# Will this change to a Trainium2 kernel pass its check?

The kernel runs 3 model parts in a row (beit, qwen317, starcoder3) on the 8 cores of one Trainium2 chip. It is written with Tile and Bass and kept as a source tree under src/, which a build step joins into one file. The check builds it, runs it in the instruction-level simulator with the race detector on, and compares the outputs with a reference. The source before the change passes.

## The change

~~~diff
--- a/src/schedule.py
+++ b/src/schedule.py
@@ -159,11 +159,7 @@
     b_mlp.activate(k, 4, n, before)
     at = mlp_down(k, at, 2, 4, n, 2)
     b_mlp.send(k, 12, (0, 1, 2), [at.w - 1])
-    norm.table(k)
-    at = q_tok.enter_sum(k, at, 1, 11)
-    warm(k, at.n, 2)
-    at = q_tok.enter_finish(k, at, 1, 14)
-    return at, done
+    return q_tok.enter_sum(k, at, 1, 11), done
 def qwen_mlp(k, at, attention_done):
     nc, s, t = k.nc, k.s, k.t
     nc.sync.wait_ge(*attention_done)
@@ -176,12 +172,11 @@
         for i in range(2):
             for h in range(2):
                 q_mlp.block(k, w + i, w, m, i, h, 13 + m)
+                if m == i == h == 0:
+                    norm.table(k)
+                    at = q_tok.enter_finish(k, at, 1, 14)
         at = at._replace(w=w + 2)
         ups.append(w + 1)
-        if m == 0:
-            at = b_mlp.leave(k, at, (12,), (0, 1, 2))
-            at = rows(k, at, t.by[:], t.brows[:], (s.nd, at.dve), (by_act, by_dve))
-            publish(k, 19, k.y[0], t.brows[:], (at.n - 2, at.n - 1))
     for part in (2, 3):
         stream.issue(k, star.loads(k, part, ((s.pw, 2 * at.w), (s.got[18], 16))))
     nc.gpsimd.wait_ge(s.sent[12], 16)
@@ -191,14 +186,19 @@
     nc.gpsimd.wait_ge(s.pw, 2 * at.w)
     exchange.grant(k, 1)
     norm.table(k)
-    for m in range(2):
-        warm(k, at.n, 5)
+    at = b_mlp.leave(k, at, (12,), (0, 1, 2))
+    at = rows(k, at, t.by[:], t.brows[:], (s.nd, at.dve), (by_act, by_act))
+    y0 = (at.n - 2, at.n - 1)
+    for m in range(2):
+        warm(k, at.n, 3)
         n = at.n
         at = s_tok.arrive_sum(k, q_tok.leave(k, at, m, 15 + m), m, n)
         warm(k, at.n, 3)
         at = s_tok.arrive_center(k, at, m)
         warm(k, at.n, 3)
         at = s_tok.arrive_finish(k, at, m, 17 + m)
+    nc.gpsimd.wait_ge(s.got[18], 16)
+    publish(k, 19, k.y[0], t.brows[:], y0)
     at = rows(k, at, t.qy[:], t.qrows[:32, :2048], (s.fn[n % 4], n // 4 + 1), (by_act, by_act))
     for n in (at.n - 4, at.n - 3):
         nc.scalar.wait_ge(s.fn[n % 4], n // 4 + 1)
~~~

## Review

The diff moves norm.table, q_tok.enter_finish, b_mlp.leave, rows and publish inside src/schedule.py and changes one argument of rows from by_dve to by_act. What do the lines around the three hunks of src/schedule.py issue before and after the moved calls?

~~~text
$ cat -n src/schedule.py | sed -n '145,224p'
145	        at = q_attn.score(k, at, m, n)
146	        warm(k, at.n, 6)
147	        at = q_attn.mix(k, at, m, u + 2 * m)
148	        warm(k, at.n, 2)
149	        if m == 0:
150	            for eng in (nc.scalar, nc.vector):
151	                for x in (5, 6):
152	                    eng.wait_ge(s.sent[x], 16)
153	        at = q_attn.project(k, at, m, at.n - 1, 10 + m)
154	    done, n = (s.pw, 2 * at.w), at.n
155	    at = b_mlp.up(k, at, 2, 4)
156	    at = q_tok.enter_sum(k, at, 0, 10)
157	    warm(k, at.n, 2)
158	    at = q_tok.enter_finish(k, at, 0, 13)
159	    b_mlp.activate(k, 4, n, before)
160	    at = mlp_down(k, at, 2, 4, n, 2)
161	    b_mlp.send(k, 12, (0, 1, 2), [at.w - 1])
162	    norm.table(k)
163	    at = q_tok.enter_sum(k, at, 1, 11)
164	    warm(k, at.n, 2)
165	    at = q_tok.enter_finish(k, at, 1, 14)
166	    return at, done
167	def qwen_mlp(k, at, attention_done):
168	    nc, s, t = k.nc, k.s, k.t
169	    nc.sync.wait_ge(*attention_done)
170	    stream.issue(k, qwen.loads(k, 4, (s.got[14], 16)))
171	    stream.issue(k, star.loads(k, 0, ()))
172	    stream.issue(k, star.loads(k, 1, ()))
173	    ups = []
174	    for m in range(2):
175	        w = at.w
176	        for i in range(2):
177	            for h in range(2):
178	                q_mlp.block(k, w + i, w, m, i, h, 13 + m)
179	        at = at._replace(w=w + 2)
180	        ups.append(w + 1)
181	        if m == 0:
182	            at = b_mlp.leave(k, at, (12,), (0, 1, 2))
183	            at = rows(k, at, t.by[:], t.brows[:], (s.nd, at.dve), (by_act, by_dve))
184	            publish(k, 19, k.y[0], t.brows[:], (at.n - 2, at.n - 1))
185	    for part in (2, 3):
186	        stream.issue(k, star.loads(k, part, ((s.pw, 2 * at.w), (s.got[18], 16))))
187	    nc.gpsimd.wait_ge(s.sent[12], 16)
188	    for m in range(2):
189	        at = q_mlp.down(k, at, m, ups[m], 10 + m)
190	        q_attn.send(k, 15 + m, m, (at.w - 2, at.w - 1))
191	    nc.gpsimd.wait_ge(s.pw, 2 * at.w)
192	    exchange.grant(k, 1)
193	    norm.table(k)
194	    for m in range(2):
195	        warm(k, at.n, 5)
196	        n = at.n
197	        at = s_tok.arrive_sum(k, q_tok.leave(k, at, m, 15 + m), m, n)
198	        warm(k, at.n, 3)
199	        at = s_tok.arrive_center(k, at, m)
200	        warm(k, at.n, 3)
201	        at = s_tok.arrive_finish(k, at, m, 17 + m)
202	    at = rows(k, at, t.qy[:], t.qrows[:32, :2048], (s.fn[n % 4], n // 4 + 1), (by_act, by_act))
203	    for n in (at.n - 4, at.n - 3):
204	        nc.scalar.wait_ge(s.fn[n % 4], n // 4 + 1)
205	    nc.scalar.copy(t.qrows[:32, 2048:], t.qrows[:32, :1024]).then_inc(s.res2, 1)
206	    return at, range(at.n - 4, at.n)
207	def publish(k, x, y, out, ends):
208	    for n in ends:
209	        k.nc.gpsimd.wait_ge(k.s.fn[n % 4], n // 4 + 1)
210	    exchange.gather_rows(k, x, y[:, :].rearrange("(m r p) f -> m r p f", p=16, r=8), out)
211	def star_mlp(k, at, y1):
212	    nc, s, t = k.nc, k.s, k.t
213	    w = at.w
214	    for m in range(2):
215	        for h in range(2):
216	            s_mlp.block(k, w + m, m, h, 17 + m)
217	    at = at._replace(w=w + 2)
218	    for eng in (nc.scalar, nc.vector):
219	        for x in (15, 16):
220	            eng.wait_ge(s.sent[x], 16)
221	    nc.gpsimd.wait_ge(s.credit[1], 16)
222	    landed(k, nc.tensor, "sbias")
223	    nc.tensor.wait_ge(s.res2, 1)
224	    for m in range(2):
~~~

The lines show that the change lets q_mlp.block run before q_tok.enter_finish with 14, and moves b_mlp.leave behind both q_mlp.down passes. Where are enter_finish, leave and the tokens code named by q_tok defined? The printed lines of the schedule name q_tok without a path, so src/qwen317/tokens.py is not yet certain.

~~~text
$ cat -n src/qwen317/tokens.py | sed -n '1,75p'
1	from src.common import exchange, norm
2	from src.common.matmul import fold
3	from src.common.types import OP
4	from src.qwen317.plan import vec
5	def arrive(k, at, x, y):
6	    nc, s, t = k.nc, k.s, k.t
7	    at = norm.rms_finish(k, at, y, None, 1024, 0, t.qzs[:])
8	    nc.gpsimd.wait_ge(s.nd, at.dve)
9	    exchange.gather(k, x, spread(t.qz[:]), t.qzs[:].rearrange("p (m t) c -> p m (t c)", t=16))
10	    nc.vector.tensor_copy(t.qx[:].rearrange("p t (h j) -> p t h j", h=2), y.unsqueeze(2).to_broadcast([128, 32, 2, 8])).then_inc(s.nd, 1)
11	    return at._replace(dve=at.dve + 1)
12	def enter_sum(k, at, m, x):
13	    nc, s, t, n = k.nc, k.s, k.t, at.n
14	    own = slice(16 * m, 16 * m + 16)
15	    nc.tensor.wait_ge(s.got[x], 16)
16	    sums = fold(k, n, [t.qgot[:, m, :]], 16)
17	    nc.vector.wait_ge(s.nd, at.dve)
18	    nc.vector.wait_ge(s.pn, n + 1)
19	    nc.vector.tensor_tensor(t.qx[:, own, :], t.qx[:, own, :], sums, op=OP.add).then_inc(s.fn[n % 4], 1)
20	    nc.vector.wait_ge(s.fn[n % 4], n // 4 + 1)
21	    return norm.rms_sum(k, at._replace(n=n + 1), t.qx[:, own, :])
22	def enter_finish(k, at, m, x):
23	    nc, s, t = k.nc, k.s, k.t
24	    own = slice(16 * m, 16 * m + 16)
25	    at = norm.rms_finish(k, at, t.qx[:, own, :], vec(k, "qwen317_g_m"), 2048, 0, t.qhs[:, own, :])
26	    nc.gpsimd.wait_ge(s.nd, at.dve)
27	    exchange.gather(k, x, spread(t.qhall[:])[:, m:m + 1], t.qhs[:, own, :].rearrange("p (m t) c -> p m (t c)", t=16))
28	    return at
29	def leave(k, at, m, x_in):
30	    nc, s, t, n = k.nc, k.s, k.t, at.n
31	    own = slice(16 * m, 16 * m + 16)
32	    nc.tensor.wait_ge(s.got[x_in], 16)
33	    sums = fold(k, n, [t.qgot[:, m, :]], 16)
34	    nc.vector.wait_ge(s.pn, n + 1)
35	    nc.vector.tensor_tensor(t.qy[:, own, :], t.qx[:, own, :], sums, op=OP.add).then_inc(s.fn[n % 4], 1)
36	    nc.vector.wait_ge(s.fn[n % 4], n // 4 + 1)
37	    return at._replace(n=n + 1)
38	def spread(hall):
39	    return hall.rearrange("p (m r t) c -> p m r (t c)", r=8, t=16)
~~~

tokens.py lines 12-28 answer the question on q_tok: enter_sum takes PSUM position n and waits nd; enter_finish has gpsimd wait nd before exchange.gather of t.qhs with 14 into t.qhall. Where do the definitions of rms_sum, rms_finish, table, warm, fold, rows, by_act, by_dve, leave, block and gather lie, and who uses t.by and t.brows?

~~~text
$ grep -rnE 'def (rms_sum|rms_finish|table|warm|fold|rows|by_act|by_dve|leave|block|down|gather|gather_rows|grant|landed|arrive_\w+)\b|t\.by\b|t\.brows\b|\bby_act =|\bby_dve =|import .*b_mlp|as b_mlp|as q_mlp' src
src/starcoder3/tokens.py:7:def arrive_sum(k, at, m, n):
src/starcoder3/tokens.py:15:def arrive_center(k, at, m):
src/starcoder3/tokens.py:17:def arrive_finish(k, at, m, x):
src/starcoder3/tokens.py:24:def leave(k, at, m, i, x_in, x_out):
src/starcoder3/mlp.py:8:def block(k, w, m, h, x):
src/starcoder3/mlp.py:24:def down(k, at, m, i, turned, x):
src/qwen317/tokens.py:29:def leave(k, at, m, x_in):
src/qwen317/mlp.py:7:def block(k, w, w_gate, m, i, h, x, between=None):
src/qwen317/mlp.py:26:def down(k, at, m, made, sent):
src/schedule.py:2:from src.beit import attention as b_attn, mlp as b_mlp, plan as beit, qkv as b_qkv, residual as b_res
src/schedule.py:10:from src.qwen317 import attention as q_attn, mlp as q_mlp, plan as qwen, qkv as q_qkv, tables, tokens as q_tok
src/schedule.py:110:    y = t.by[:, 48:, :]
src/schedule.py:183:            at = rows(k, at, t.by[:], t.brows[:], (s.nd, at.dve), (by_act, by_dve))
src/schedule.py:184:            publish(k, 19, k.y[0], t.brows[:], (at.n - 2, at.n - 1))
src/common/norm.py:4:def table(k):
src/common/norm.py:6:def block(tile, t, c):
src/common/norm.py:51:def rms_sum(k, at, x):
src/common/norm.py:60:def rms_finish(k, at, x, g, d, eps, out):
src/common/warm.py:2:def warm(k, n, count):
src/common/stream.py:14:def landed(k, eng, *names):
src/common/evac.py:1:def by_act(k, out, bank, full, free):
src/common/evac.py:4:def by_dve(k, out, bank, full, free):
src/common/rows.py:2:def rows(k, at, y, out, ready, copies):
src/common/matmul.py:19:def fold(k, n, parts, chunks):
src/common/exchange.py:4:def gather(k, x, out, in_):
src/common/exchange.py:7:def gather_rows(k, x, out, in_):
src/common/exchange.py:13:def grant(k, c):
src/beit/mlp.py:46:def down(k, at, m, i, turned, sent):
src/beit/mlp.py:61:def leave(k, at, x_in, tiles):
src/beit/mlp.py:66:    return residual.add(k, at._replace(n=n + 1), n, sums, "ls_m", o.start, o.stop, t.by[:, o, :])
~~~

The grep put block at src/qwen317/mlp.py line 7, down at line 26, rows at src/common/rows.py line 2 and b_mlp.leave at src/beit/mlp.py line 61. The diff puts enter_finish after the first q_mlp.block. Does block wait, on the tensor engine or another, for the gather 14 or 13 that enter_finish issues, and which nd, pw or pn counts does it use?

~~~text
$ cat -n src/qwen317/mlp.py | sed -n '1,60p'
1	from src.common.arena import narrow16, wide
2	from src.common.evac import by_act, by_dve
3	from src.common.matmul import accumulate, accumulate_begin, flip
4	from src.common.stream import landed
5	from src.common.types import AF, OP
6	from src.qwen317.plan import part
7	def block(k, w, w_gate, m, i, h, x, between=None):
8	    nc, s, t = k.nc, k.s, k.t
9	    bank, cols = wide(k, w)[:, 512 * h:512 * h + 384], slice(384 * h, 384 * h + 384)
10	    if h == 0:
11	        nc.tensor.wait_ge(s.got[x], 16)
12	        landed(k, nc.tensor, *(("qwgate",), ("qwup0", "qwup1"))[i])
13	        nc.tensor.wait_ge(s.fw[w % 2], 2 * (w // 2))
14	    left, right = lambda j: t.qhall[:, m * 128:m * 128 + 128, j], lambda j: t.qgu_w[:, i, j, cols]
15	    if between is not None:
16	        accumulate_begin(k, bank, left, right, 8)
17	        between()
18	    accumulate(k, bank, left, right, 16, first=8 * (between is not None)).then_inc(s.pw, 1)
19	    if i == 0:
20	        nc.scalar.wait_ge(s.pw, 2 * w + 1 + h)
21	        nc.scalar.activation(t.qact[:, m, cols], bank, AF.Silu).then_inc(s.fw[w % 2], 1)
22	    else:
23	        nc.vector.wait_ge(s.fw[w_gate % 2], 2 * (w_gate // 2) + 2)
24	        nc.vector.wait_ge(s.pw, 2 * w + 1 + h)
25	        nc.vector.tensor_tensor(t.qhr[:, m, cols], t.qact[:, m, cols], bank, op=OP.mult).then_inc(s.fw[w % 2], 1)
26	def down(k, at, m, made, sent):
27	    nc, s, t, n = k.nc, k.s, k.t, at.n
28	    nc.tensor.wait_ge(s.fw[made % 2], 2 * (made // 2) + 2)
29	    flip(k, n, t.qhr[:, m, :], 6)
30	    by_dve(k, t.qhidt[:, m, :], narrow16(k, n)[:, :768], (s.pn, n + 1), s.fn[n % 4])
31	    landed(k, nc.tensor, "qdown")
32	    nc.tensor.wait_ge(s.fn[n % 4], n // 4 + 1)
33	    nc.scalar.wait_ge(s.sent[sent], 16)
34	    nc.vector.wait_ge(s.sent[sent], 16)
35	    for i in range(2):
36	        w = at.w + i
37	        nc.tensor.wait_ge(s.fw[w % 2], 2 * (w // 2))
38	        for h in range(2):
39	            cols, half = slice(1024 * i + 512 * h, 1024 * i + 512 * h + 512), slice(512 * h, 512 * h + 512)
40	            accumulate(k, wide(k, w)[:, half], lambda c: t.qhidt[:, m, c * 128:c * 128 + 128], lambda c: t.qdown_w[:, c, cols], 6).then_inc(s.pw, 1)
41	            (by_act if h else by_dve)(k, part(k, m)[:, cols], wide(k, w)[:, half], (s.pw, 2 * w + 1 + h), s.fw[w % 2])
42	    return at._replace(n=n + 1, w=at.w + 2)
~~~

mlp.py lines 10-13 answer that block has the tensor engine wait got[x] and fw, and with i 0 the scalar engine applies Silu at line 21. down has tensor wait fw of made at line 28 before flip. For the moved norm.table and rms_finish: which engines, activation tables, nd counts and scratch tiles do norm.py's rms_sum and rms_finish use?

~~~text
$ cat -n src/common/norm.py | sed -n '1,80p'
1	from src.common.arena import narrow
2	from src.common.types import AF, AX, OP
3	from src.common.vectors import long, wide
4	def table(k):
5	    k.nc.scalar.preload_act_table_set("natural_log_exp_and_others")
6	def block(tile, t, c):
7	    return tile[:, :t * c].rearrange("p (t c) -> p t c", c=c)
8	def across(k, n, step, t):
9	    nc, s = k.nc, k.s
10	    nc.tensor.wait_ge(s.fn[n % 4], n // 4)
11	    nc.tensor.wait_ge(s.nd, step)
12	    nc.tensor.matmul(narrow(k, n)[:, :t], k.t.ones[:], k.t.nsum[:, :t], start=True, stop=True).then_inc(s.pn, 1)
13	def rstd(k, at, n, t, d, eps):
14	    nc, s = k.nc, k.s
15	    r = k.t.nrstd[:, :t]
16	    nc.scalar.wait_ge(s.pn, n + 1)
17	    nc.scalar.activation(r, narrow(k, n)[:, :t], AF.Ln, bias=k.t.eps[:, eps:eps + 1], scale=1.0 / d).then_inc(s.fn[n % 4], 1)
18	    nc.scalar.wait_ge(s.fn[n % 4], n // 4 + 1)
19	    nc.scalar.activation(r, r, AF.Exp, scale=-0.5).then_inc(s.na, 1)
20	def ln_sum(k, at, x):
21	    nc, s = k.nc, k.s
22	    nc.vector.wait_ge(s.nd, at.dve)
23	    nc.vector.tensor_reduce(k.t.nsum[:, :x.shape[1]], x, axis=AX.X, op=OP.add).then_inc(s.nd, 1)
24	    return at._replace(dve=at.dve + 1)
25	def ln_center(k, at, x, d):
26	    nc, s, n, q = k.nc, k.s, at.n, at.dve
27	    _, t, c = x.shape
28	    cent, sq = block(k.t.nx, t, c), block(k.t.nsq, t, c)
29	    across(k, n, q, t)
30	    nc.vector.wait_ge(s.pn, n + 1)
31	    nc.vector.scalar_tensor_tensor(cent, wide(narrow(k, n)[:, :t], c), -1.0 / d, x, op0=OP.mult, op1=OP.add).then_inc(s.fn[n % 4], 1)
32	    nc.vector.wait_ge(s.fn[n % 4], n // 4 + 1)
33	    nc.vector.tensor_tensor(sq, cent, cent, op=OP.mult).then_inc(s.nd, 1)
34	    nc.vector.wait_ge(s.nd, q + 1)
35	    nc.vector.tensor_reduce(k.t.nsum[:, :t], sq, axis=AX.X, op=OP.add).then_inc(s.nd, 1)
36	    return at._replace(n=n + 1, dve=q + 2)
37	def ln_finish(k, at, g, b, d, eps, out):
38	    nc, s, n, q = k.nc, k.s, at.n, at.dve
39	    _, t, c = out.shape
40	    cent, sq = block(k.t.nx, t, c), block(k.t.nsq, t, c)
41	    across(k, n, q, t)
42	    nc.vector.wait_ge(s.nd, q)
43	    nc.vector.tensor_tensor(sq, cent, long(g, t), op=OP.mult).then_inc(s.nd, 1)
44	    rstd(k, at, n, t, d, eps)
45	    nc.vector.wait_ge(s.na, at.norm + 1)
46	    nc.vector.wait_ge(s.nd, q + 1)
47	    nc.vector.tensor_tensor(sq, sq, wide(k.t.nrstd[:, :t], c), op=OP.mult).then_inc(s.nd, 1)
48	    nc.vector.wait_ge(s.nd, q + 2)
49	    nc.vector.tensor_tensor(out, sq, long(b, t), op=OP.add).then_inc(s.nd, 1)
50	    return at._replace(n=n + 1, norm=at.norm + 1, dve=q + 3)
51	def rms_sum(k, at, x):
52	    nc, s, q = k.nc, k.s, at.dve
53	    _, t, c = x.shape
54	    sq = block(k.t.nsq, t, c)
55	    nc.vector.wait_ge(s.nd, q)
56	    nc.vector.tensor_tensor(sq, x, x, op=OP.mult).then_inc(s.nd, 1)
57	    nc.vector.wait_ge(s.nd, q + 1)
58	    nc.vector.tensor_reduce(k.t.nsum[:, :t], sq, axis=AX.X, op=OP.add).then_inc(s.nd, 1)
59	    return at._replace(dve=q + 2)
60	def rms_finish(k, at, x, g, d, eps, out):
61	    nc, s, n, q = k.nc, k.s, at.n, at.dve
62	    _, t, c = x.shape
63	    across(k, n, q, t)
64	    if g is not None:
65	        xg = block(k.t.nx, t, c)
66	        nc.vector.tensor_tensor(xg, x, long(g, t), op=OP.mult).then_inc(s.nd, 1)
67	        x, q = xg, q + 1
68	    rstd(k, at, n, t, d, eps)
69	    nc.vector.wait_ge(s.na, at.norm + 1)
70	    nc.vector.wait_ge(s.nd, q)
71	    nc.vector.tensor_tensor(out, x, wide(k.t.nrstd[:, :t], c), op=OP.mult).then_inc(s.nd, 1)
72	    return at._replace(n=n + 1, norm=at.norm + 1, dve=q + 1)
~~~

The change reorders rows and sets its evacuators to by_act twice; the grep put rows at src/common/rows.py line 2. For the readiness pair s.nd with at.dve and the two copies: which engine waits, which fn slots and PSUM position do they consume, and how large is the output that both copies write?

~~~text
$ cat -n src/common/rows.py | sed -n '1,30p'
1	from src.common.arena import narrow
2	def rows(k, at, y, out, ready, copies):
3	    nc, s = k.nc, k.s
4	    _, t, c = y.shape
5	    nc.tensor.wait_ge(*ready)
6	    for i in range(c // 4):
7	        n, h, half = at.n + i, i // 2, i % 2
8	        nc.tensor.wait_ge(s.fn[n % 4], n // 4)
9	        for j in range(8):
10	            last = nc.tensor.matmul(narrow(k, n)[:t, j::8], y[:, :, h * 8 + j], k.t.ident[:, 64 * half:64 * half + 64], start=True, stop=True)
11	        last.then_inc(s.pn, 1)
12	        copies[i % 2](k, out[:, i * 512:i * 512 + 512], narrow(k, n)[:t, :], (s.pn, n + 1), s.fn[n % 4])
13	    return at._replace(n=at.n + c // 4)
~~~

norm.py lines 8-19 and 60-72 answer that rms_finish, with across and rstd, waits nd, na and pn; the matmul of across reads nsum, while nx is written and read by vector. rows.py lines 5-13 show tensor wait the pair passed as ready (nd for t.by), then fn per position, with the two copies taken in turn. The moved leave, rows and publish now follow grant and down. Where are brows, by, bgot, qgot, qhs, qhall and sgot placed in SBUF, and with whom do they share bytes?

~~~text
$ grep -rnE '"?(brows|by|b?got|bland|qgot|sgot|qgot|qact|qhr|qhs|qhall|qrows|nsum|nx|nsq|qhidt|qy|qx)"?( ?[:,=]| ?\()|grant|credit|\bbgot|\bqgot|\bsgot' src
src/starcoder3/tokens.py:34:                nc.tensor.matmul(bank, t.sel[:], t.sgot[:, m, cols], start=False, stop=True).then_inc(s.pw, 1)
src/starcoder3/mlp.py:35:    exchange.scatter(k, x, t.sgot[:, m:m + 1, piece], t.spart[:, m:m + 1, piece])
src/starcoder3/plan.py:18:    *stack(Q + 73_728, 7, 7, ("sgot", [128, 2, 3072], BF)),
src/starcoder3/plan.py:21:UNDER_OUT = ("qact", "qhr", "qhidt", "bqkv_w", "bo_w", "bup_w", "bdown_w", "sup1_w")
src/qwen317/tokens.py:16:    sums = fold(k, n, [t.qgot[:, m, :]], 16)
src/qwen317/tokens.py:33:    sums = fold(k, n, [t.qgot[:, m, :]], 16)
src/qwen317/plan.py:9:    *stack(4_096, 0, 9, ("qvec", [128, 80], BF), ("qvecf", [128, 80], F32), ("qms", [128, 2, 3], F32), ("qy", [128, 32, 16], BF)),
src/qwen317/plan.py:17:    *stack(A + 62_720, 5, 9, ("qrows", [33, 3072], BF)),
src/qwen317/plan.py:19:    *stack(A + 42_752, 4, 5, ("qhall", [128, 256, 16], BF)),
src/qwen317/plan.py:20:    *stack(A + 50_944, 2, 5, ("qhs", [128, 32, 16], BF), ("qzs", [128, 32, 8], BF)),
src/qwen317/plan.py:21:    *stack(A + 52_480, 2, 6, ("qx", [128, 32, 16], F32)),
src/qwen317/plan.py:22:    *stack(A + 16_384, 3, 6, ("qgot", [128, 2, 2048], BF)),
src/qwen317/plan.py:25:    *stack(arena.BEIT_W, 5, 5, ("qact", [128, 2, 768], F32), ("qhr", [128, 2, 768], BF), ("qhidt", [128, 2, 768], BF)),
src/qwen317/attention.py:60:    exchange.scatter(k, x, k.t.qgot[:, m:m + 1, :], part(k, m)[:].unsqueeze(1))
src/schedule.py:43:        nc.gpsimd.wait_ge(s.credit_sent[c], 16)
src/schedule.py:75:    exchange.grant(k, 0)
src/schedule.py:76:    nc.gpsimd.wait_ge(s.credit[0], 16)
src/schedule.py:192:    exchange.grant(k, 1)
src/schedule.py:221:    nc.gpsimd.wait_ge(s.credit[1], 16)
src/common/norm.py:28:    cent, sq = block(k.t.nx, t, c), block(k.t.nsq, t, c)
src/common/norm.py:40:    cent, sq = block(k.t.nx, t, c), block(k.t.nsq, t, c)
src/common/norm.py:54:    sq = block(k.t.nsq, t, c)
src/common/norm.py:65:        xg = block(k.t.nx, t, c)
src/common/exchange.py:13:def grant(k, c):
src/common/exchange.py:14:    return k.nc.gpsimd.remote_sem_update_broadcast(remote_sem=k.s.credit[c], local_sem=k.s.credit_sent[c])
src/common/sems.py:20:        got=many("got", EXCHANGES), sent=many("sent", EXCHANGES),
src/common/sems.py:21:        credit=many("credit", 6), credit_sent=many("credit_sent", 6),
src/beit/mlp.py:15:    sums = fold(k, n, [tiles_of(k, "bgot", (m,))[:, 0, :] for m in tiles], 8)
src/beit/mlp.py:60:    exchange.scatter(k, x, tiles_of(k, "bgot", tiles), tiles_of(k, "bpart", tiles))
src/beit/mlp.py:65:    sums = fold(k, n, [tiles_of(k, "bgot", (m,))[:, 0, :] for m in tiles], 8)
src/beit/plan.py:9:           ("mx", [128, 4], F32), ("rs", [128, 4], F32), ("nsum", [128, 48], F32), ("nrstd", [128, 48], F32),
src/beit/plan.py:14:    *stack(arena.ACTS, 1, 5, ("bgot_r", [128, 3, 1024], BF)),
src/beit/plan.py:15:    *stack(arena.ACTS + 6_144, 1, 2, ("bgot_l", [128, 2, 1024], BF)),
src/beit/plan.py:27:    *stack(arena.ACTS + 56_064, 1, 7, ("nx", [128, 512], F32), ("nsq", [128, 512], F32)),
src/beit/plan.py:28:    *stack(16_384, 2, 9, ("by", [128, 80, 8], BF)),
src/beit/plan.py:29:    *stack(arena.ACTS + 60_160, 5, 9, ("brows", [80, 1024], BF)),
src/beit/attention.py:51:    exchange.scatter(k, x, tiles_of(k, "bgot", tiles), tiles_of(k, "bpart", tiles))
~~~

The placements printed bgot_r at arena.ACTS with range 1 to 5, brows at arena.ACTS plus 60,160 with range 5 to 9, qgot at A plus 16,384 with range 3 to 6, and sgot at Q plus 73,728 with 7. From these, which tiles whose range reaches 5 or beyond share bytes with brows or bgot_r, and do star tiles start inside range 5?

~~~text
$ grep -rnE 'stack\(.*, [0-9], [5-9],|^(A|Q|ACTS|BEIT_W|STAR|W|S|B|[A-Z_]+) = |def stack|\bPHASES?\b|k\.stage|enter\(' src
src/main.py:2:ALL = ("core_a", "core_b", "hbm")
src/starcoder3/tokens.py:15:def arrive_center(k, at, m):
src/starcoder3/tokens.py:16:    return norm.ln_center(k, at, k.t.sx[:, 16 * m:16 * m + 16, :], 3072)
src/starcoder3/config.py:1:TILES = 2
src/starcoder3/config.py:3:EPS = 1
src/starcoder3/plan.py:6:ROWS = [
src/starcoder3/plan.py:7:    *stack(14_848, 0, 9, ("srow", [1, 768], BF)),
src/starcoder3/plan.py:8:    *stack(6_144, 0, 9, ("pick", [33, 32], BF)),
src/starcoder3/plan.py:9:    *stack(Q, 4, 7, ("sup0_w", [128, 16, 768], BF)),
src/starcoder3/plan.py:10:    *stack(arena.BEIT_W + 12_288, 5, 7, ("sup1_w", [128, 8, 768], BF)),
src/starcoder3/plan.py:11:    *stack(Q + 36_864, 6, 7, ("sdown_w", [128, 6, 3072], BF)),
src/starcoder3/plan.py:12:    *stack(A + 10_240, 5, 6, ("shall0", [128, 128, 24], BF)),
src/starcoder3/plan.py:13:    *stack(A + 24_576, 5, 7, ("shall1", [128, 128, 24], BF)),
src/starcoder3/plan.py:14:    *stack(A + 37_376, 5, 7, ("sx", [128, 32, 24], F32), ("shs", [128, 32, 24], BF)),
src/starcoder3/plan.py:15:    *stack(Q + 86_016, 6, 7, ("shr", [128, 2, 768], BF)),
src/starcoder3/plan.py:16:    *stack(A, 7, 7, ("spart", [128, 2, 3072], BF), ("shidt", [128, 2, 768], BF)),
src/starcoder3/plan.py:17:    *stack(A + 42_752, 7, 7, ("srows", [16, 6, 1024], BF)),
src/starcoder3/plan.py:18:    *stack(Q + 73_728, 7, 7, ("sgot", [128, 2, 3072], BF)),
src/starcoder3/plan.py:19:    *stack(arena.BEIT_W, 7, 7, *((f"sout{i}", [128, 1024], BF) for i in range(6))),
src/starcoder3/plan.py:21:UNDER_OUT = ("qact", "qhr", "qhidt", "bqkv_w", "bo_w", "bup_w", "bdown_w", "sup1_w")
src/qwen317/config.py:1:TILES = 2
src/qwen317/config.py:4:SCALE = 0.088388348
src/qwen317/config.py:5:EPS = 0
src/qwen317/plan.py:5:VECTORS = ("qwen317_g_a", "qwen317_g_m", "starcoder3_g_m", "starcoder3_b_m")
src/qwen317/plan.py:6:STARTS = (0, 16, 32, 56, 80)
src/qwen317/plan.py:7:A = arena.ACTS
src/qwen317/plan.py:8:ROWS = [
src/qwen317/plan.py:9:    *stack(4_096, 0, 9, ("qvec", [128, 80], BF), ("qvecf", [128, 80], F32), ("qms", [128, 2, 3], F32), ("qy", [128, 32, 16], BF)),
src/qwen317/plan.py:11:    *stack(arena.QWEN_W + 24_576, 0, 5, ("qgu_w", [128, 2, 16, 768], BF)),
src/qwen317/plan.py:12:    *stack(arena.QWEN_W + 73_728, 4, 5, ("qdown_w", [128, 6, 2048], BF)),
src/qwen317/plan.py:17:    *stack(A + 62_720, 5, 9, ("qrows", [33, 3072], BF)),
src/qwen317/plan.py:19:    *stack(A + 42_752, 4, 5, ("qhall", [128, 256, 16], BF)),
src/qwen317/plan.py:20:    *stack(A + 50_944, 2, 5, ("qhs", [128, 32, 16], BF), ("qzs", [128, 32, 8], BF)),
src/qwen317/plan.py:21:    *stack(A + 52_480, 2, 6, ("qx", [128, 32, 16], F32)),
src/qwen317/plan.py:22:    *stack(A + 16_384, 3, 6, ("qgot", [128, 2, 2048], BF)),
src/qwen317/plan.py:23:    *stack(A + 30_720, 3, 6, ("qpart0", [128, 2048], BF)),
src/qwen317/plan.py:24:    *stack(A + 6_144, 3, 6, ("qpart1", [128, 2048], BF)),
src/qwen317/plan.py:25:    *stack(arena.BEIT_W, 5, 5, ("qact", [128, 2, 768], F32), ("qhr", [128, 2, 768], BF), ("qhidt", [128, 2, 768], BF)),
src/schedule.py:88:    at = b_mlp.enter_center(k, at, last)
src/schedule.py:96:    at = b_mlp.enter_center(k, at, rest)
(70 lines in all)
~~~

The grep gave shall0 at A plus 10,240, range 5 to 6, shall1 at A plus 24,576, sx at A plus 37,376, all beginning in range 5; its list stopped at 40 of 70 and lacked the beit rows and the value of ACTS. Which beit tiles at arena.ACTS offsets, residual ones included, share bytes with shall0, shall1, sx or shs through range 5?

~~~text
$ cat -n src/beit/plan.py | sed -n '1,55p'
1	from concourse import bass
2	from src.common import arena
3	from src.common.arena import stack
4	from src.common.stream import by_features, by_rows
5	from src.common.types import BF, F32
6	VECTORS = ("g_a", "b_a", "b_o", "ls_a", "g_m", "b_m", "b_down", "ls_m")
7	ROWS = [
8	    *stack(1_920, 0, 9, ("bvec", [128, 64], BF), ("bvecf", [128, 64], F32), ("lsbo", [128, 8], F32), ("lsbd", [128, 8], F32),
9	           ("mx", [128, 4], F32), ("rs", [128, 4], F32), ("nsum", [128, 48], F32), ("nrstd", [128, 48], F32),
10	           ("bst", [128, 2, 2, 6], F32), ("bmv", [128, 5, 2], F32), ("brs", [128, 5], F32), ("brow", [1, 512], BF)),
11	    *stack(arena.BEIT_W, 0, 1, ("bqkv_w", [128, 3, 8, 128], BF), ("bo_w", [128, 1024], BF)),
12	    *stack(arena.BEIT_W + 8_192, 0, 4, ("bup_w", [128, 8, 512], BF), ("bdown_w", [128, 4, 1024], BF)),
13	    *stack(arena.ACTS, 0, 0, ("bx", [128, 5, 1024], BF), ("bh0", [128, 8, 640], BF), ("bxn", [128, 2, 1024], BF)),
14	    *stack(arena.ACTS, 1, 5, ("bgot_r", [128, 3, 1024], BF)),
15	    *stack(arena.ACTS + 6_144, 1, 2, ("bgot_l", [128, 2, 1024], BF)),
16	    *stack(arena.ACTS + 10_240, 1, 4, ("bhall_r", [128, 384, 8], BF)),
17	    *stack(arena.ACTS + 16_384, 1, 2, ("bhall_l", [128, 256, 8], BF)),
18	    *stack(arena.ACTS + 20_480, 1, 1, ("bpts", [128, 2, 640], BF), ("bmix", [128, 128], BF)),
19	    *stack(arena.ACTS + 24_576, 0, 4, ("bpart_r", [128, 3, 1024], BF)),
20	    *stack(arena.ACTS + 30_720, 0, 2, ("bpart_l", [128, 2, 1024], BF)),
21	    *stack(arena.ACTS + 34_816, 0, 5, ("bxt", [128, 80, 8], F32)),
22	    *stack(arena.ACTS + 37_376, 0, 4, ("bhs", [128, 80, 8], BF)),
23	    *stack(arena.ACTS + 38_656, 0, 1, ("bqkv", [128, 5, 384], BF), ("bqkt", [128, 3, 640], BF), ("bpos", [128, 2, 1152], BF), ("bp", [128, 2, 2, 640], BF)),
24	    *stack(arena.ACTS + 38_656, 2, 4, ("bhr", [128, 2, 512], BF), ("bhidt", [128, 2, 512], BF)),
25	    *stack(arena.ACTS + 56_064, 0, 0, ("bxr", [80, 1024], BF), ("bbias", [1, 384], BF)),
26	    *stack(12_288, 0, 0, ("bbiasf", [128, 384], F32)),
27	    *stack(arena.ACTS + 56_064, 1, 7, ("nx", [128, 512], F32), ("nsq", [128, 512], F32)),
28	    *stack(16_384, 2, 9, ("by", [128, 80, 8], BF)),
29	    *stack(arena.ACTS + 60_160, 5, 9, ("brows", [80, 1024], BF)),
30	]
31	def loads(k, part):
32	    ins, t = k.ins, k.t
33	    x = lambda m: (f"bx{m}", [(t.bx[:, m, :], ins["beit_x"][m * 128:m * 128 + 128, :])], None)
34	    if part == 0:
35	        yield x(0)
36	        yield x(1)
37	        for i, n in enumerate("qkv"):
38	            yield f"bw{n}", [(t.bqkv_w[:, i], ins[f"beit_w_{n}"].rearrange("(p j) n -> p j n", j=8))], None
39	        for m in range(2, 5):
40	            yield x(m)
41	        return
42	    yield "bxr", [(t.bxr[16 * m:16 * m + 16, :], ins["beit_x"][bass.ds(k.pid * 16 + m * 128, 16), :]) for m in range(5)], None
43	    rows = [ins["beit_pos_bias"][e:e + 1, 0:1152] for e in range(2)]
44	    yield "bpos", [(t.bpos[:, e, :], bass.AP(row.tensor, row.offset, [[1, 128], [1, 1152]])) for e, row in enumerate(rows)], None
45	    yield "bo_w", [(t.bo_w[:], ins["beit_w_o"][:, :])], None
46	def mlp_loads(k):
47	    ins, t = k.ins, k.t
48	    yield "bup_w", by_features(t.bup_w, ins["beit_w_up"], 0), None
49	    yield "bdown_w", by_rows(t.bdown_w, ins["beit_w_down"], 1024), None
50	def vec(k, name, f32=True):
51	    i = VECTORS.index(name)
52	    return (k.t.bvecf if f32 else k.t.bvec)[:, 8 * i:8 * i + 8]
53	def tiles_of(k, name, tiles):
54	    last = tiles[0] >= 3
55	    whole = getattr(k.t, f"{name}_{'l' if last else 'r'}")[:]
~~~

Beit plan lines 14-29 answer that bgot_r ends at ACTS plus 6,144 and bxt ends at ACTS plus 37,376, where sx begins, so no bytes meet there. The diff runs the first block, which waits qwgate, after loads that wait got[14] and before gather 14. On which engine does stream.issue queue, and which part carries qwgate, qwup0, qwup1 and qdown?

~~~text
$ grep -rnE 'qwgate|qwup|"qdown"|def issue|def loads|stream\.issue|qwen\.loads|part == |def landed|dma_start|eng\.wait|\.wait_ge\(\*|s\.load|k\.landed|k\.slot|for .* in loads|sync' src
src/starcoder3/plan.py:22:def loads(k, part, gates):
src/starcoder3/plan.py:25:        k.nc.sync.wait_ge(*gate)
src/starcoder3/plan.py:26:    if part == 0:
src/starcoder3/plan.py:28:    elif part == 1:
src/qwen317/mlp.py:12:        landed(k, nc.tensor, *(("qwgate",), ("qwup0", "qwup1"))[i])
src/qwen317/mlp.py:31:    landed(k, nc.tensor, "qdown")
src/qwen317/plan.py:27:def loads(k, part, gate=None):
src/qwen317/plan.py:30:    if part == 0:
src/qwen317/plan.py:34:    elif part == 1:
src/qwen317/plan.py:36:        yield "qwgate", half(0, "gate", 0) + half(0, "gate", 1), gate
src/qwen317/plan.py:38:        yield f"qwup{part - 2}", half(1, "up", part - 2), gate
src/qwen317/plan.py:40:        yield "qdown", by_rows(t.qdown_w, ins["qwen317_w_down"], 1024), gate
src/qwen317/plan.py:44:        eng.dma_start(t.qcs[:, i], ins[f"qwen317_{n}"].rearrange("(m t) d -> t m d", t=128)).then_inc(sem, 16)
src/qwen317/plan.py:46:        eng.dma_start(t.qg[:, i], ins[f"qwen317_{n}"][:].unsqueeze(0).to_broadcast([128, 128])).then_inc(sem, 16)
src/schedule.py:31:        with tc.If(nc.sync.partition_id() == 0):
src/schedule.py:33:                nc.sync.dma_start(outs[i][:, :], k.y[i][:, :])
src/schedule.py:36:                    nc.sync.dma_start(outs[2][128 * m:128 * m + 128, 1024 * i:1024 * i + 1024], getattr(t, f"sout{3 * m + i}")[:])
src/schedule.py:48:    stream.issue(k, beit.loads(k, 0))
src/schedule.py:49:    vectors.load(k, nc.scalar, s.vec, t.bvec, [f"beit_{n}" for n in beit.VECTORS[:2]])
src/schedule.py:51:        nc.scalar.dma_start(t.bbias[:, i * 128:i * 128 + 128], k.ins[f"beit_b_{n}"][:].unsqueeze(0)).then_inc(s.vec, 16)
src/schedule.py:57:    vectors.load(k, nc.gpsimd, s.vec2, t.bvec[:, 16:], [f"beit_{n}" for n in beit.VECTORS[2:]])
src/schedule.py:58:    nc.gpsimd.dma_start(t.brow[:], k.ins["beit_b_up"][:].unsqueeze(0)).then_inc(s.vec2, 16)
src/schedule.py:59:    vectors.load(k, nc.gpsimd, s.vec2, t.qvec, qwen.VECTORS)
src/schedule.py:61:    nc.gpsimd.dma_start(t.srow[:], k.ins["starcoder3_b_up"][:].unsqueeze(0)).then_inc(s.vec2, 16)
src/schedule.py:62:    k.pid = nc.sync.partition_id()
src/schedule.py:63:    stream.issue(k, beit.loads(k, 1))
src/schedule.py:64:    stream.issue(k, qwen.loads(k, 0))
src/schedule.py:65:    stream.issue(k, beit.mlp_loads(k))
src/schedule.py:67:        stream.issue(k, qwen.loads(k, part), 2)
src/schedule.py:83:        eng.wait_ge(s.cd, 13)
src/schedule.py:152:                    eng.wait_ge(s.sent[x], 16)
src/schedule.py:169:    nc.sync.wait_ge(*attention_done)
src/schedule.py:170:    stream.issue(k, qwen.loads(k, 4, (s.got[14], 16)))
src/schedule.py:171:    stream.issue(k, star.loads(k, 0, ()))
src/schedule.py:172:    stream.issue(k, star.loads(k, 1, ()))
src/schedule.py:186:        stream.issue(k, star.loads(k, part, ((s.pw, 2 * at.w), (s.got[18], 16))))
src/schedule.py:220:            eng.wait_ge(s.sent[x], 16)
src/common/stream.py:2:def issue(k, loads, depth=LOADS):
src/common/stream.py:4:    for name, dmas, gate in loads:
src/common/stream.py:6:            nc.sync.wait_ge(*gate)
(55 lines in all)
~~~

The listing shows star loads and stream line 6 waiting on sync, qwgate and qwup apart from qdown, and only part 4 called with got[14]; landed's body and the parts of line 67 were not shown. The moved leave calls residual.add at src/beit/mlp.py line 66. What precedes the beit residual in leave before by is ready?

~~~text
$ grep -rnE 'def add|def leave|sums|ls_m|t\.bxt|s\.nd|s\.fn|vector\.|return residual|dve=|o = |got\[' src/beit
src/beit/mlp.py:12:    nc, t, n, o = k.nc, k.t, at.n, own(k, tiles)
src/beit/mlp.py:14:        nc.tensor.wait_ge(k.s.got[x], 16)
src/beit/mlp.py:15:    sums = fold(k, n, [tiles_of(k, "bgot", (m,))[:, 0, :] for m in tiles], 8)
src/beit/mlp.py:16:    at = residual.add(k, at._replace(n=n + 1), n, sums, "ls_a", o.start, o.stop, t.bxt[:, o, :])
src/beit/mlp.py:17:    return norm.ln_sum(k, at, t.bxt[:, o, :])
src/beit/mlp.py:19:    return norm.ln_center(k, at, k.t.bxt[:, own(k, tiles), :], 1024)
src/beit/mlp.py:21:    nc, s, t, o = k.nc, k.s, k.t, own(k, tiles)
src/beit/mlp.py:23:    nc.gpsimd.wait_ge(s.nd, at.dve)
src/beit/mlp.py:26:    return residual.add_bias(k, at, o.start, o.stop)
src/beit/mlp.py:29:    nc.tensor.wait_ge(s.got[x], 16)
src/beit/mlp.py:31:    nc.tensor.wait_ge(s.fn[n % 4], n // 4)
src/beit/mlp.py:39:    nc.scalar.activation(k.t.bhr[:, i % 2, :], narrow(k, n), AF.Gelu_apprx_tanh).then_inc(s.fn[n % 4], 1)
src/beit/mlp.py:42:    k.nc.tensor.wait_ge(k.s.fn[made % 4], made // 4 + 1)
src/beit/mlp.py:44:    by_dve(k, k.t.bhidt[:, i % 2, :], narrow16(k, n)[:, :512], (k.s.pn, n + 1), k.s.fn[n % 4])
src/beit/mlp.py:49:    nc.tensor.wait_ge(s.fn[turned % 4], turned // 4 + 1)
src/beit/mlp.py:61:def leave(k, at, x_in, tiles):
src/beit/mlp.py:62:    t, n, o = k.t, at.n, own(k, tiles)
src/beit/mlp.py:64:        k.nc.tensor.wait_ge(k.s.got[x], 16)
src/beit/mlp.py:65:    sums = fold(k, n, [tiles_of(k, "bgot", (m,))[:, 0, :] for m in tiles], 8)
src/beit/mlp.py:66:    return residual.add(k, at._replace(n=n + 1), n, sums, "ls_m", o.start, o.stop, t.by[:, o, :])
src/beit/plan.py:6:VECTORS = ("g_a", "b_a", "b_o", "ls_a", "g_m", "b_m", "b_down", "ls_m")
src/beit/ln.py:9:    nc.vector.bn_stats(t.bst[:, m % 2, 0], t.bx[:, m, :512])
src/beit/ln.py:10:    nc.vector.bn_stats(t.bst[:, m % 2, 1], t.bx[:, m, 512:]).then_inc(s.bs, 1)
src/beit/ln.py:11:    nc.vector.wait_ge(s.bs, m + 1)
src/beit/ln.py:12:    nc.vector.bn_aggr(t.bmv[:, m], t.bst[:, m % 2]).then_inc(s.bm, 1)
src/beit/ln.py:21:        nc.vector.wait_ge(s.pn, slot["T", m - 2] + 1)
src/beit/ln.py:22:    nc.vector.wait_ge(s.br, 2 * m + 2)
src/beit/ln.py:23:    nc.vector.tensor_scalar(t.bxn[:, m % 2], t.bx[:, m], t.bmv[:, m, 0:1], t.brs[:, m:m + 1], op0=OP.subtract, op1=OP.mult).then_inc(s.bx, 1)
src/beit/ln.py:26:    nc.tensor.wait_ge(s.fn[n % 4], n // 4)
src/beit/ln.py:32:    by_act(k, t.bh0[:, :, m * 128:m * 128 + 128], bank.rearrange("p (j q) -> p j q", j=8), (s.pn, n + 1), s.fn[n % 4])
src/beit/attention.py:12:        nc.tensor.wait_ge(s.fn[n % 4], n // 4 + 1)
src/beit/attention.py:28:    (by_act if e else by_dve)(k, k.t.bpts[:, e, :], narrow16(k, n)[:, :640], (k.s.pn, n + 1), k.s.fn[n % 4])
src/beit/attention.py:31:    nc.tensor.wait_ge(s.fn[n % 4], n // 4)
src/beit/attention.py:35:        nc.tensor.wait_ge(s.fn[(n0 + e) % 4], (n0 + e) // 4 + 1)
src/beit/attention.py:39:    by_act(k, t.bmix[:], bank, (s.pn, n + 1), s.fn[n % 4])
src/beit/attention.py:44:        nc.tensor.wait_ge(s.fn[q % 4], q // 4)
src/beit/attention.py:45:        nc.tensor.wait_ge(s.fn[mixed % 4], mixed // 4 + 1)
src/beit/attention.py:47:        by_act(k, tiles_of(k, "bpart", (m,))[:, 0, i * 512:i * 512 + 512], narrow(k, q), (s.pn, q + 1), s.fn[q % 4])
src/beit/attention.py:50:        k.nc.gpsimd.wait_ge(k.s.fn[n % 4], n // 4 + 1)
src/beit/qkv.py:15:    nc.vector.wait_ge(s.vec, VEC)
(73 lines in all)
~~~

src/beit/mlp.py lines 61-66 show leave waiting got, folding bgot_r and passing sums to residual.add into by; the engine and counts inside residual.add were not shown. After the move, the positions before the arrive loop end with rows, whose scalar copies tensor need not have seen complete. Does warm wait fn before writing a bank, do fold and flip, and how do by_act and landed wait?

~~~text
$ grep -rnE 'tensor\.(wait|matmul|transpose)|def (warm|fold|flip|narrow|narrow16|wide|landed|issue|by_act|by_dve|gather|gather_rows|accumulate)\b|count|eng\.|for .* parts|nc\.sync|(scalar|vector)\.(wait_ge\(\*|copy|activation\(out|tensor_copy)|free, 1|wait_ge\(\*full|psum\[|bank\[' src/common
src/common/norm.py:10:    nc.tensor.wait_ge(s.fn[n % 4], n // 4)
src/common/norm.py:11:    nc.tensor.wait_ge(s.nd, step)
src/common/norm.py:12:    nc.tensor.matmul(narrow(k, n)[:, :t], k.t.ones[:], k.t.nsum[:, :t], start=True, stop=True).then_inc(s.pn, 1)
src/common/warm.py:2:def warm(k, n, count):
src/common/warm.py:4:    nc.tensor.wait_ge(s.fn[n % 4], n // 4)
src/common/warm.py:5:    for _ in range(count):
src/common/warm.py:6:        nc.tensor.matmul(narrow(k, n), k.t.ident[:], k.t.zeros[:], start=True, stop=True)
src/common/arena.py:22:def wide(k, w):
src/common/arena.py:23:    return k.psum[:, w % 2 * 1024:w % 2 * 1024 + 1024]
src/common/arena.py:24:def narrow(k, n):
src/common/arena.py:26:    return k.psum[:, b * 512:b * 512 + 512]
src/common/arena.py:27:def narrow16(k, n):
src/common/stream.py:2:def issue(k, loads, depth=LOADS):
src/common/stream.py:6:            nc.sync.wait_ge(*gate)
src/common/stream.py:10:                nc.sync.wait_ge(ring[(i - depth) % LOADS], 16 * ((i - depth) // LOADS + 1))
src/common/stream.py:11:            nc.sync.dma_start(dst, src).then_inc(ring[i % LOADS], 16)
src/common/stream.py:14:def landed(k, eng, *names):
src/common/stream.py:17:            eng.wait_ge(k.s.ld[i % LOADS], 16 * (i // LOADS + 1))
src/common/evac.py:1:def by_act(k, out, bank, full, free):
src/common/evac.py:2:    k.nc.scalar.wait_ge(*full)
src/common/evac.py:3:    k.nc.scalar.copy(out, bank).then_inc(free, 1)
src/common/evac.py:4:def by_dve(k, out, bank, full, free):
src/common/evac.py:5:    k.nc.vector.wait_ge(*full)
src/common/evac.py:6:    k.nc.vector.tensor_copy(out, bank).then_inc(free, 1)
src/common/rows.py:5:    nc.tensor.wait_ge(*ready)
src/common/rows.py:8:        nc.tensor.wait_ge(s.fn[n % 4], n // 4)
src/common/rows.py:10:            last = nc.tensor.matmul(narrow(k, n)[:t, j::8], y[:, :, h * 8 + j], k.t.ident[:, 64 * half:64 * half + 64], start=True, stop=True)
src/common/consts.py:29:        nc.vector.tensor_copy(t.pick[:32, :], t.ident[:32, :32])
src/common/vectors.py:6:        eng.dma_start(dst[:, at:at + n].rearrange("p (h j) -> p h j", j=8), v[:].rearrange("(h p j) -> p h j", p=128, j=8)).then_inc(sem, 16)
src/common/vectors.py:11:def wide(v, c):
src/common/matmul.py:2:def accumulate(k, out, left, right, n, row=None, first=0):
src/common/matmul.py:5:        last = nc.tensor.matmul(out, left(j), right(j), start=j == 0, stop=j == n - 1 and row is None)
src/common/matmul.py:7:        last = nc.tensor.matmul(out, k.t.one[:], row, start=False, stop=True)
src/common/matmul.py:11:        k.nc.tensor.matmul(out, left(j), right(j), start=j == 0, stop=False)
src/common/matmul.py:12:def flip(k, n, rows, count):
src/common/matmul.py:15:    nc.tensor.wait_ge(s.fn[n % 4], n // 4)
src/common/matmul.py:16:    for i in range(count):
src/common/matmul.py:17:        last = nc.tensor.transpose(bank[:, i * 128:i * 128 + 128], rows[:, i * 128:i * 128 + 128], k.t.ident[:])
src/common/matmul.py:19:def fold(k, n, parts, chunks):
src/common/matmul.py:22:    nc.tensor.wait_ge(s.fn[n % 4], n // 4)
(43 lines in all)
~~~

The last grep shows warm, flip, fold, across and rows waiting fn on tensor before reusing a position, and by_act waiting the pair passed as full (pn from rows); the landed loop waits only its ring counts. residual.add's body, line 66 of src/schedule.py with the parts of line 67, and the bodies of arrive_sum and arrive_finish were not shown and stay open. Does the changed kernel pass the check?

## Verdict

1. The change runs enter_finish and gather 14 after the first q_mlp.block, moves b_mlp.leave and rows behind both down passes and the grant, and publishes 19 after got[18].
2. Cycle: mlp.py 11-13 make that block wait got[13], qwgate and fw; gather 13 is issued at schedule.py 158. Sync waits got[14] at 170, but qwen plan line 40 puts qdown there, apart from qwgate; that line 67 issues qwgate earlier is likely, not read. Blocks with m 1 wait got[14] after enter_finish.
3. Late reads: bgot_r ends at ACTS+6,144 (3*1024*2 bytes); shall0 begins at 10,240. bxt, 34,816+80*8*4, ends at 37,376, where sx begins. Spart covers bgot_r from range 7. The grant concerns credit[1], awaited at 221, and sgot lies at Q+73,728.
4. Late gather: brows at 60,160 holds 2,048 bytes, ends at 62,208, before qrows at 62,720; nx and nsq end at 60,160.
5. Positions: across, fold, flip, rows and warm wait fn n//4 on tensor, so new bank neighbours are ordered. Publish waits the saved y0 positions; later counts only exceed them.
6. Both by_act copies wait pn and increment fn once, as by_dve did.
7. Weightiest risk: the got[14] cycle, which likely does not arise. Open: residual.add scratch, the bodies of arrive_sum and arrive_finish, and gather_rows; line 16-17 of beit mlp.py suggests nd orders residual.add. Likely passes.

Forecast: passes.

## The check

~~~text
tile_stack_beit_qwen317_starcoder3.py: 33 modules, 1300 lines
Relative error of output 0 in the simulator: 3.371e-03
Relative error of output 1 in the simulator: 4.970e-03
Relative error of output 2 in the simulator: 5.536e-03
1 passed
~~~

## What the pass rests on

The check passed with errors of 3.371e-03, 4.970e-03 and 5.536e-03, so the answer passes held, though its reasons stay to be tested. The weightiest risk was the cycle through got[14]. If enter_finish is issued just after the first block of m 1 instead of m 0, does the kernel stop on that cycle?

The guard is that enter_finish for m 1 stands ahead of the first m 1 block on tensor. That block waits got[14] (mlp.py line 11), while gather 14 waits nd on gpsimd (tokens.py lines 26-27). That nd count needs the vector multiply, which waits na; na needs scalar, which waits pn from the matmul of across on tensor (norm.py lines 12-19 and 60-72). With across behind the block, these waits close a cycle on each core, and the kernel should deadlock.

~~~diff
--- a/src/schedule.py
+++ b/src/schedule.py
@@ -172,7 +172,7 @@
         for i in range(2):
             for h in range(2):
                 q_mlp.block(k, w + i, w, m, i, h, 13 + m)
-                if m == i == h == 0:
+                if m == 1 and i == h == 0:
                     norm.table(k)
                     at = q_tok.enter_finish(k, at, 1, 14)
         at = at._replace(w=w + 2)
~~~

Deadlock, likely in the run rather than at the build: tensor waits for got[14], gpsimd for nd before gather 14 and sync for got[14], so the message likely names a semaphore of exchange 14.

~~~text
tile_stack_beit_qwen317_starcoder3.py: 33 modules, 1300 lines
E   concourse.bass_interp.DeadlockException: Deadlock detected!
Core 3 deadlocked waiting for Sem154 (got14), sem=0 is_ge 16 in I-1945
Core 3 deadlocked waiting for Sem130 (nd), sem=28 is_ge 29 in I-2166
Core 3 deadlocked waiting for Sem101 (pw), sem=54 is_ge 55 in I-2152
Core 3 deadlocked waiting for Sem154 (got14), sem=0 is_ge 16 in I-2129
Core 3 deadlocked waiting for Sem131 (na), sem=4 is_ge 5 in I-2163
(cores stuck: [0, 1, 2, 3, 4, 5, 6, 7]; every core's waits and its program are in check.log)
1 failed
~~~

## Why

In src/schedule.py the changed kernel still calls q_tok.enter_finish for m 1 ahead of the first q_mlp.block with m 1, whose tensor wait on got[14] (src/qwen317/mlp.py, line 11) needs gather 14. Gather 14 follows a gpsimd wait on nd (src/qwen317/tokens.py); in src/common/norm.py that count depends, through na and pn, on the matmul of across on tensor. The printed try called enter_finish behind that block, and the run deadlocked: all eight cores stuck, core 3 listing waits on got14, nd, na and pw. The runs do not isolate the moved b_mlp.leave, rows and publish, or the second by_act; they passed together. Where enter_finish for m 1 stood ahead of the first m 1 block, before the change and in the version that passed, the check passed; where it stood behind, the run deadlocked.

Read before the verdict: src/schedule.py:145-224, src/qwen317/tokens.py:1-75, src/qwen317/mlp.py:1-60, src/common/norm.py:1-80, src/common/rows.py:1-30, src/beit/plan.py:1-55.
